# Will this change to a Trainium2 kernel pass its check?

The kernel runs 3 model parts in a row (beit, dsv2, gptneo) on the 8 cores of one Trainium2 chip. It is written with Tile and Bass and kept as a source tree under src/, which a build step joins into one file. The check builds it, runs it in the instruction-level simulator with the race detector on, and compares the outputs with a reference. The source before the change passes.

## The change

~~~diff
--- a/src/beit/weights.py
+++ b/src/beit/weights.py
@@ -3,6 +3,7 @@
 from src.common.norms import fold_gain
 from src.common.types import ALU
 from src.common.vectors import load
+EARLY = 5
 INTO = ("g_a", "b_a")
 VECS = ("b_o", "ls_a", "g_m", "b_m", "b_down", "ls_m")
 def vec(b, name):
@@ -23,13 +24,13 @@
     for n, name in enumerate(("w_q", "w_k", "w_v")):
         k.nc.sync.dma_start(b.wqkv[:, n], k.ins["beit_" + name][:, :].rearrange("(p j) n -> p j n", j=J))
 def out(k, b):
-    k.stream.load([(b.wo, [(b.wo[:], k.ins["beit_w_o"][:, :].rearrange("(r p) n -> p r n", p=128))])])
+    k.stream.load([(b.wo, [(b.wo[:], k.ins["beit_w_o"][:, :].rearrange("(r p) n -> p r n", p=128))])], depth=EARLY)
 def second(k, b):
     i = k.ins
     k.stream.load([
         (b.wup, [(b.wup[:], i["beit_w_up"][:, :].rearrange("(j p) n -> p j n", p=128))]),
         (b.wdown, [(b.wdown[:], i["beit_w_down"][:, :].rearrange("(m p) n -> p m n", p=128))]),
-    ])
+    ], depth=EARLY)
 def bias(k, b):
     bias = vec(b, "b_a")
     b.bias_ps, b.row_ps = k.arena.ps("mix", [128, 2]), k.arena.ps("gemm", [1, 128])
--- a/src/common/stream.py
+++ b/src/common/stream.py
@@ -1,17 +1,19 @@
-RING = 4
+RING = 2
 LIMIT = 2048
 class Stream:
     def __init__(self, k):
         self.k, self.turn = k, 0
         self.ring = [k.tc.alloc_semaphore(f"stream{i}") for i in range(RING)]
-    def load(self, loads, after=None):
+    def load(self, loads, after=None, depth=2):
         tc = self.k.tc
         for tile, pieces in loads:
             sem = self.ring[self.turn % RING]
             self.turn += 1
             pieces = [part for dst, src in pieces for part in split(dst, src)]
             with tc.tile_critical(name=f"load{self.turn}", done={(sem, 16 * len(pieces)): [tile]}) as section:
-                for dst, src in pieces:
+                for i, (dst, src) in enumerate(pieces):
+                    if i >= depth:
+                        self.k.nc.sync.wait_ge(sem, 16 * (i - depth + 1))
                     self.k.nc.sync.dma_start(dst, src).then_inc(sem, 16)
             if after:
                 self.k.order.wait(section, after)
~~~

## Review

The change cuts the ring in src/common/stream.py from 4 semaphores to 2 and adds waits on partial counts inside a load. This read asks how the unchanged Stream class splits pieces, which engine issues them, and what orders one load after another.

~~~text
$ cat -n src/common/stream.py | sed -n '1,60p'
1	RING = 4
2	LIMIT = 2048
3	class Stream:
4	    def __init__(self, k):
5	        self.k, self.turn = k, 0
6	        self.ring = [k.tc.alloc_semaphore(f"stream{i}") for i in range(RING)]
7	    def load(self, loads, after=None):
8	        tc = self.k.tc
9	        for tile, pieces in loads:
10	            sem = self.ring[self.turn % RING]
11	            self.turn += 1
12	            pieces = [part for dst, src in pieces for part in split(dst, src)]
13	            with tc.tile_critical(name=f"load{self.turn}", done={(sem, 16 * len(pieces)): [tile]}) as section:
14	                for dst, src in pieces:
15	                    self.k.nc.sync.dma_start(dst, src).then_inc(sem, 16)
16	            if after:
17	                self.k.order.wait(section, after)
18	def split(dst, src):
19	    width = 2 * dst.shape[-1]
20	    if len(dst.shape) == 2 or width > LIMIT:
21	        if width <= LIMIT:
22	            return [(dst, src)]
23	        step = LIMIT // 2
24	        cols = [slice(a, min(a + step, dst.shape[-1])) for a in range(0, dst.shape[-1], step)]
25	        if len(dst.shape) == 2:
26	            return [(dst[:, c], src[:, c]) for c in cols]
27	        return [(dst[:, i, c], src[:, i, c]) for i in range(dst.shape[1]) for c in cols]
28	    step, n = max(1, LIMIT // width), dst.shape[1]
29	    return [(dst[:, a:min(a + step, n)], src[:, a:min(a + step, n)]) for a in range(0, n, step)]
~~~

The old lines hold no wait between the pieces that sync issues, and done counts 16 per piece. The change touches Stream.load and its ring of semaphores. This search asks which lines in the whole of src/ call stream.load, build a Stream, or use wait_ge, tile_critical or alloc_semaphore.

~~~text
$ grep -rnE 'stream|Stream|wait_ge|tile_critical|alloc_semaphore|then_inc|sem_clear' src
src/gptneo/weights.py:11:    k.stream.load([(g.k_past, [(g.k_past[:], rows("k_past"))]), (g.v_past, [(g.v_past[:], rows("v_past"))])], after)
src/gptneo/weights.py:14:    k.stream.load([
src/schedule.py:71:def stream_experts(k, d, count, after):
src/schedule.py:72:    k.stream.load(d.loads[:count], after)
src/schedule.py:106:        stream_experts(k, d, 2, after="h2")
src/schedule.py:149:        stream_experts(k, d, 3, after="kv")
src/schedule.py:167:        stream_experts(k, d, 1, after="part5")
src/schedule.py:175:        stream_experts(k, d, len(d.loads), after="h3")
src/common/section.py:31:        with self.k.tc.tile_critical(name=self.name, done=done) as section:
src/common/section.py:38:                        getattr(nc, engine).wait_ge(sems[other], n)
src/common/section.py:40:                fn().then_inc(sems[engine], 1)
src/common/section.py:43:    return {e: k.tc.alloc_semaphore(f"section_{e}") for e in ENGINES}
src/common/stream.py:3:class Stream:
src/common/stream.py:6:        self.ring = [k.tc.alloc_semaphore(f"stream{i}") for i in range(RING)]
src/common/stream.py:13:            with tc.tile_critical(name=f"load{self.turn}", done={(sem, 16 * len(pieces)): [tile]}) as section:
src/common/stream.py:15:                    self.k.nc.sync.dma_start(dst, src).then_inc(sem, 16)
src/common/machine.py:6:from src.common.stream import Stream
src/common/machine.py:14:        self.stream = Stream(self)
src/common/exchange.py:19:        with self.k.tc.collective(replica_groups=GROUPS, shared_outs=list(dsts), sems=len(dsts), stream=f"lane{self.turn}") as cc:
src/beit/weights.py:26:    k.stream.load([(b.wo, [(b.wo[:], k.ins["beit_w_o"][:, :].rearrange("(r p) n -> p r n", p=128))])])
src/beit/weights.py:29:    k.stream.load([
src/dsv2/weights.py:18:    k.stream.load([(d.wkv_raw, [(d.wkv_raw[:], by_group(k.ins["dsv2_w_kv"][:, :]))])])
src/dsv2/weights.py:20:    k.stream.load([(d.wq_raw, [(d.wq_raw[:], by_group(k.ins["dsv2_w_q"][:, :]))])])
src/dsv2/weights.py:22:    k.stream.load([(d.wlift, [(d.wlift[:], by_group(k.ins["dsv2_w_lift"][:, :]))])], after)
src/dsv2/weights.py:24:    k.stream.load([(d.wo2, [(d.wo2[:], k.ins["dsv2_w_o"][:, :].rearrange("(e p) n -> p e n", p=128))])], after)
src/dsv2/weights.py:36:    k.stream.load([(d.wd, [
~~~

Hazards: a partial wait met by different pieces; a ring semaphore reused before its reset; sync blocked mid-load. This search asks which pages in docs describe done sections, reuse of a semaphore by a second section, and waits on DMA increments.

~~~text
$ grep -rnE 'done=|tile_critical|partial|in flight|out of order|race detector|any order' docs
(library or docs, not printed)
~~~

The search pointed to docs/trainium-docs/programming-models/02-tile.md lines 118 to 160 on done sections and to 05-dma-engines.md line 152 on shared semaphores. This read asks how Tile orders a second section on the same semaphore and what waits in the body mean.

~~~text
$ cat -n docs/trainium-docs/programming-models/02-tile.md | sed -n '116,172p'
(library or docs, not printed)
~~~

The guide 02-tile.md answered for sections with done=: the values listed count from the section's entry, and the body's increments of a listed semaphore are held back until the earlier section on it has reached its count (increments from other cores are not held). Open now is the partial wait. This read of the pointed-to 05-dma-engines.md line 152 asks what a wait below the full count proves.

~~~text
$ cat -n docs/trainium-docs/engines/05-dma-engines.md | sed -n '135,175p'
(library or docs, not printed)
~~~

Page 05-dma-engines.md answered that a partial count proves no particular piece when two DMAs in flight share a semaphore. A further question beside the DMA page: which lines in lib/concourse define the race detector rule for semaphores, so that a wait with two DMAs in flight on one semaphore can be judged by what it reports.

~~~text
$ grep -rnE 'semaphore race|SemaphoreRace|semaphore_race|ambiguous|sem.*race' lib/concourse
(library or docs, not printed)
~~~

The search pointed to race_detector.pyi line 42 for SemaphoreRace. This read asks what that class reports and whether unordered increments alone suffice.

~~~text
$ cat -n lib/concourse/race_detector.pyi | sed -n '1,80p'
(library or docs, not printed)
~~~

The stub race_detector.pyi names SemaphoreRace without its rule. Load widths and piece counts for the dsv2 sections are not shown so far. This read asks which tiles src/dsv2/weights.py loads and how their pieces split against a depth of 2.

~~~text
$ cat -n src/dsv2/weights.py | sed -n '1,50p'
1	import concourse.bass as bass
2	from src.common.vectors import load
3	from src.dsv2.config import EXPERT, L, MIXED, N, OWN, PART, SET, SETS, SHARED, T
4	def by_group(ap):
5	    return ap.rearrange("(n p) c -> p n c", p=128)
6	def gain(d, name):
7	    at = {"g_a": 0, "g_m": N, "g_c": 2 * N}[name]
8	    return d.gains[:, at:at + (L if name == "g_c" else N)]
9	def vectors(k, d, me):
10	    nc, i = k.nc, k.ins
11	    load(k, d.gain_rows, [i["dsv2_" + name][:] for name in ("g_a", "g_m", "g_c")])
12	    for n, name in enumerate(("cos", "sin")):
13	        table = i["dsv2_" + name]
14	        nc.gpsimd.dma_start(d.staged[:, n, 0:T // 128, :], table[:, :].rearrange("(i p) c -> p i c", p=128))
15	        for s in range(SETS):
16	            nc.gpsimd.dma_start(d.staged[0:OWN, n, T // 128 + s, :], table[bass.ds(me * OWN + SET * s, OWN), :])
17	def latents(k, d):
18	    k.stream.load([(d.wkv_raw, [(d.wkv_raw[:], by_group(k.ins["dsv2_w_kv"][:, :]))])])
19	def queries(k, d):
20	    k.stream.load([(d.wq_raw, [(d.wq_raw[:], by_group(k.ins["dsv2_w_q"][:, :]))])])
21	def lift(k, d, after):
22	    k.stream.load([(d.wlift, [(d.wlift[:], by_group(k.ins["dsv2_w_lift"][:, :]))])], after)
23	def out(k, d, after):
24	    k.stream.load([(d.wo2, [(d.wo2[:], k.ins["dsv2_w_o"][:, :].rearrange("(e p) n -> p e n", p=128))])], after)
25	def experts(k, d):
26	    loads = []
27	    for parts, name in ((d.wg, "dsv2_w_gate"), (d.wu, "dsv2_w_up")):
28	        src = by_group(k.ins[name][0])
29	        loads += [(part, [(part[:], src[:, i * PART:(i + 1) * PART])]) for i, part in enumerate(parts)]
30	    for tile, name in ((d.wsg, "dsv2_w_sg"), (d.wsu, "dsv2_w_su")):
31	        loads.append((tile, [(tile[:], by_group(k.ins[name][:, :]))]))
32	    return loads
33	def down(k, d, after):
34	    expert, shared = k.ins["dsv2_w_down"][0], k.ins["dsv2_w_sd"]
35	    whole, (a, s) = EXPERT // 128, MIXED
36	    k.stream.load([(d.wd, [
37	        (d.wd[:, 0:whole, :], expert[0:whole * 128, :].rearrange("(k p) n -> p k n", p=128)),
38	        (d.wd[:, whole, :], shared[0:128, :]),
39	        (d.wd[0:a, whole + 1, :], expert[whole * 128:EXPERT, :]),
40	        (d.wd[a:a + s, whole + 1, :], shared[128:SHARED, :]),
41	    ])], after)
~~~

Piece counts for the dsv2 loads are still not shown. This search asks for the shapes placed in src/dsv2 and the constants that set them.

~~~text
$ grep -rnE 'self\.(w[a-z0-9_]*|k_past)\b.*(sb|=)|^(T, |N |L|PART|EXPERT|SHARED|MIXED|PARTS|D)|^[A-Z, ]*(EXPERT|PART|SHARED|MIXED)[A-Z, ]* = ' src/dsv2
src/dsv2/config.py:2:T, D, EPS = 384, 2048, 1e-6
src/dsv2/config.py:10:N = BLOCKS * J
src/dsv2/config.py:14:LAT = 512
src/dsv2/config.py:15:L = LAT // 128
src/dsv2/config.py:17:EXPERT, SHARED = 704, 176
src/dsv2/config.py:18:PART = 4
src/dsv2/config.py:20:MIXED = (64, 48)
src/dsv2/config.py:21:LAST = 16
src/dsv2/plan.py:19:        self.wq_raw = sb("w_raw", 0, [P, N, HEADS * QDIM], BF, "wq_raw")
src/dsv2/plan.py:20:        self.wkv_raw = sb("w_raw", 12 * KB, [P, N, L * P + 64], BF, "wkv_raw")
src/dsv2/plan.py:23:        self.wq = sb("w_eff", 0, [P, J, HEADS * QDIM], BF, "wq")
src/dsv2/plan.py:24:        self.wkv = sb("w_eff", 6 * KB, [P, J, L * P + 64], BF, "wkv")
src/dsv2/plan.py:25:        self.wlift = sb("w_att", 0, [P, L, HEADS * (NOPE + VDIM)], BF, "wlift")
src/dsv2/plan.py:26:        self.wo2 = sb("w_att", 4 * KB, [P, HEADS, N * P], BF, "wo2")
src/dsv2/plan.py:30:        self.wg = [sb("w_moe", part * i, [P, PART, EXPERT], BF, f"wg{i}") for i in range(N // PART)]
src/dsv2/plan.py:31:        self.wu = [sb("w_moe", 22 * KB + part * i, [P, PART, EXPERT], BF, f"wu{i}") for i in range(N // PART)]
src/dsv2/plan.py:32:        self.wsg = sb("w_moe", 44 * KB, [P, N, SHARED], BF, "wsg")
src/dsv2/plan.py:33:        self.wsu = sb("w_moe", 49 * KB + 512, [P, N, SHARED], BF, "wsu")
src/dsv2/plan.py:35:        self.wd = self.sb("w_raw", 0, [P, HTILES, N * P], BF, "wd")
~~~

wkv_raw has 16 rows of 1152 bytes, one piece each, so the wait at depth 2 fires. This search asks which lines of 05-dma-engines.md advise on DMAs sharing a semaphore.

~~~text
$ grep -rnE '[Tt]wo DMAs|share(s|d)? (one|a) semaphore|one semaphore|SemaphoreRace|detector|simulator (reports|refuses|rejects)' docs/trainium-docs/engines/05-dma-engines.md
(library or docs, not printed)
~~~

The page confirms at line 152 that two DMAs in flight on one semaphore mix their counts, and points at line 423 to DMAs through one engine. This read asks whether issue order on sync could make piece 0 land before piece 1.

~~~text
$ cat -n docs/trainium-docs/engines/05-dma-engines.md | sed -n '419,436p'
(library or docs, not printed)
~~~

The page answered no: descriptors that share an SDMA engine's queue start in order, but when a later one completes an earlier one need not have finished writing, and nothing orders DMAs across the 16 engines. So a partial count with two in flight names no piece. The detector's own rule stays unread. Does the check report that wait?

## Verdict

1. The change cuts RING from 4 to 2 and adds, in each load, a sync wait before piece i once i reaches depth. Before, src/common/stream.py lines 14-15 held no wait; the done value, 16 per piece, was the full sum.
2. Ring reuse: 02-tile.md says that with done= the values listed count from the section's entry, and that the body's increments of a listed semaphore are held back until the earlier section on it has reached its count (increments from other cores are not held). The loads here increment from their own core, so reuse of a ring semaphore is covered.
3. Blocking: the new threshold counts pieces already issued in the same body, so it can be reached. A cycle through sections moved by Tile was not excluded and stays open, weighed as unlikely.
4. Memory: no placement changes, and readers still wait for the full done value, which proves every piece landed.
5. Partial wait: wkv_raw is [P, N, L * P + 64], with N 16 and L 4: rows of 2 * 576 = 1152 bytes under LIMIT 2048 give one row per piece, 16 pieces. At i = 2 with depth 2 sync waits for 16 * (2 - 2 + 1) = 16 while pieces 0 and 1, each adding 16, are in flight. Either, or a mix, meets it: 05-dma-engines.md lines 152 and 423 give no landing order.
6. This weighs most. The detector's rule was not found in the stub; it likely reports this wait as a semaphore race, though no data depends on it.

Forecast: semaphore race.

## The check

~~~text
tile_stack_beit_dsv2_gptneo.py: 47 modules, 1688 lines
E   concourse.bass_interp.WorkerRaceCondition: Worker process crashed during simulation: 1 (exit code 1), 2 (exit code 1), 3 (exit code 1), 4 (exit code 1), 5 (exit code 1), 6 (exit code 1), 7 (exit code 1), 8 (exit code 1)
E   Worker 1 raised bass_rust.SemaphoreRace: SP (I-206) waits for semaphore $101 stream0 >= 16, which can be met by SP (I-200) (incremented it to 16) and also by SP (I-204) (incremented it to 80): on hardware the wait may pass after either.
E   (The other workers' errors are in this exception's `raised`, and on stderr.)
1 failed
~~~

## Finding the cause

The message answers that SP's wait for stream0 at 16 can be met by I-200 or by I-204, which reached 80. This search asks what check.log says of those instructions, with their names and source lines.

~~~text
$ grep -rnE 'SemaphoreRace|I-20[0-6]\b|stream0|weights.py|stream.py' check.log
42:bass_rust.SemaphoreRace: SP (I-206) waits for semaphore $101 stream0 >= 16, which can be met by SP (I-200) (incremented it to 16) and also by SP (I-204) (incremented it to 80): on hardware the wait may pass after either.
56:bass_rust.SemaphoreRace: SP (I-206) waits for semaphore $101 stream0 >= 16, which can be met by SP (I-200) (incremented it to 16) and also by SP (I-204) (incremented it to 80): on hardware the wait may pass after either.
70:bass_rust.SemaphoreRace: SP (I-206) waits for semaphore $101 stream0 >= 16, which can be met by SP (I-200) (incremented it to 16) and also by SP (I-204) (incremented it to 80): on hardware the wait may pass after either.
84:bass_rust.SemaphoreRace: SP (I-206) waits for semaphore $101 stream0 >= 16, which can be met by SP (I-200) (incremented it to 16) and also by SP (I-204) (incremented it to 80): on hardware the wait may pass after either.
98:bass_rust.SemaphoreRace: SP (I-206) waits for semaphore $101 stream0 >= 16, which can be met by SP (I-200) (incremented it to 16) and also by SP (I-204) (incremented it to 80): on hardware the wait may pass after either.
112:bass_rust.SemaphoreRace: SP (I-206) waits for semaphore $101 stream0 >= 16, which can be met by SP (I-200) (incremented it to 16) and also by SP (I-204) (incremented it to 80): on hardware the wait may pass after either.
126:bass_rust.SemaphoreRace: SP (I-206) waits for semaphore $101 stream0 >= 16, which can be met by SP (I-200) (incremented it to 16) and also by SP (I-204) (incremented it to 80): on hardware the wait may pass after either.
140:bass_rust.SemaphoreRace: SP (I-206) waits for semaphore $101 stream0 >= 16, which can be met by SP (I-200) (incremented it to 16) and also by SP (I-204) (incremented it to 80): on hardware the wait may pass after either.
155:E   Worker 1 raised bass_rust.SemaphoreRace: SP (I-206) waits for semaphore $101 stream0 >= 16, which can be met by SP (I-200) (incremented it to 16) and also by SP (I-204) (incremented it to 80): on hardware the wait may pass after either.
~~~

A count of 80 is five pieces, so a load with depth 5 had more than five pieces. This search asks which shapes the beit tiles wo, wup and wdown have in src/beit, and so which load it was.

~~~text
$ grep -rnE '"(wo|wup|wdown)"|self\.(wo|wup|wdown)|beit_w_(o|up|down)|stream|HID|HEADS' src/beit
src/beit/config.py:3:HEADS = 2
src/beit/config.py:6:HID = 512
src/beit/config.py:7:M = HID // 128
src/beit/config.py:15:    "beit_w_up": (None, ALL8), "beit_b_up": (ALL8,), "beit_w_down": (ALL8, None),
src/beit/plan.py:1:from src.beit.config import HEADS, HID, J, M, OWN, SETS, T, TILES
src/beit/plan.py:9:        self.wo = sb("w_a", 6 * KB, [P, CORES, J * P], BF, "wo")
src/beit/plan.py:10:        self.wup = sb("w_a", 22 * KB, [P, J, HID], BF, "wup")
src/beit/plan.py:11:        self.wdown = sb("w_a", 30 * KB, [P, M, J * P], BF, "wdown")
src/beit/plan.py:31:        self.bias = sb("act", 27 * KB, [P, HEADS, 896], BF, "bias")
src/beit/plan.py:32:        self.v = sb("act", 33 * KB + 512, [P, TILES, HEADS, P], BF, "v")
src/beit/plan.py:33:        self.raw_bias = sb("act", 37 * KB, [P, HEADS, 896], BF, "raw_bias")
src/beit/plan.py:41:        return s, p, self.small("low", [P, HEADS * TILES], F32), sums
src/beit/plan.py:43:        return [self.sb("act", (37 + 4 * h) * KB, [P, TILES, T], BF, f"pT{h}") for h in range(HEADS)]
src/beit/attention.py:2:from src.beit.config import HEAD, HEADS, PIECES, TILES
src/beit/attention.py:10:    for h in range(HEADS):
src/beit/attention.py:15:    for h in range(HEADS):
src/beit/attention.py:23:    units = [(h, i) for h in range(HEADS) for i in range(TILES)]
src/beit/attention.py:77:    for h in range(HEADS):
src/beit/weights.py:27:    k.stream.load([(b.wo, [(b.wo[:], k.ins["beit_w_o"][:, :].rearrange("(r p) n -> p r n", p=128))])], depth=EARLY)
src/beit/weights.py:30:    k.stream.load([
src/beit/weights.py:31:        (b.wup, [(b.wup[:], i["beit_w_up"][:, :].rearrange("(j p) n -> p j n", p=128))]),
src/beit/weights.py:32:        (b.wdown, [(b.wdown[:], i["beit_w_down"][:, :].rearrange("(m p) n -> p m n", p=128))]),
src/beit/qkv.py:2:from src.beit.config import HEAD, HEADS, J, SCALE, TILES
src/beit/qkv.py:18:    ps = k.arena.ps("gemm", [128, TILES, HEADS, HEAD])
~~~

The plan answers that wo is [P, CORES, J * P], 8 rows of 2048 bytes, so 8 pieces at depth 5, which matches the count of 80; the lines printed from check.log name no tile. Does a wait for all issued pieces, at each multiple of depth, pass?

The check names a wait by SP for stream0 at 16 that I-200, which took it to 16, and I-204, which took it to 80, can both meet. The first load on stream0 is likely wo: src/beit/plan.py line 9 gives [P, CORES, J * P], so rows of 2 * 1024 = 2048 bytes and, with CORES 8, 8 pieces. With depth=EARLY, 5 pieces are issued and 5 * 16 = 80 can be added before piece 5; its wait is 16 * (5 - 5 + 1) = 16. Nothing orders the landing of those pieces, so any of them can bring the count to 16. The added line wait_ge(sem, 16 * (i - depth + 1)) in src/common/stream.py set it off, since a count below the sum of the pieces issued does not show which of them landed.

~~~diff
--- a/src/common/stream.py
+++ b/src/common/stream.py
@@ -12,8 +12,8 @@
             pieces = [part for dst, src in pieces for part in split(dst, src)]
             with tc.tile_critical(name=f"load{self.turn}", done={(sem, 16 * len(pieces)): [tile]}) as section:
                 for i, (dst, src) in enumerate(pieces):
-                    if i >= depth:
-                        self.k.nc.sync.wait_ge(sem, 16 * (i - depth + 1))
+                    if i and i % depth == 0:
+                        self.k.nc.sync.wait_ge(sem, 16 * i)
                     self.k.nc.sync.dma_start(dst, src).then_inc(sem, 16)
             if after:
                 self.k.order.wait(section, after)
~~~

The check likely passes: each wait in a load now names the sum of all pieces issued before it in that body, so no subset can meet it. Two ring semaphores and at most depth pieces in flight per load remain; the pieces go out in batches.

~~~text
tile_stack_beit_dsv2_gptneo.py: 47 modules, 1688 lines
Relative error of output 0 in the simulator: 3.499e-03
Relative error of output 1 in the simulator: 6.287e-03
Relative error of output 2 in the simulator: 6.807e-03
1 passed
~~~

## Why

In src/common/stream.py the change makes sync wait, before piece i of a load once i reaches depth, for 16 * (i - depth + 1) on the semaphore that every piece of that load increments by 16. With depth 5, five pieces are issued before the first such wait, which asks for 16. The check raised SemaphoreRace: SP's wait for stream0 at 16 could be met by I-200, which took it to 16, and also by I-204, which took it to 80. The message names no tile; wo, with 8 pieces at depth 5, fits. Changing only the wait's condition and count, with RING still 2, gave a pass.

In these runs, a wait inside a load for less than its issued pieces could add failed, while waits for their full sum held.

Read before the verdict: src/common/stream.py:1-60, docs/trainium-docs/programming-models/02-tile.md:116-172, docs/trainium-docs/engines/05-dma-engines.md:135-175, lib/concourse/race_detector.pyi:1-80, src/dsv2/weights.py:1-50, docs/trainium-docs/engines/05-dma-engines.md:419-436.
